# Will this change to a Trainium2 kernel pass its check?

The kernel runs 3 model parts in a row (dcn, ernie, nllbd) on the 8 cores of one Trainium2 chip. It is written with Tile and Bass and kept as a source tree under src/, which a build step joins into one file. The check builds it, runs it in the instruction-level simulator with the race detector on, and compares the outputs with a reference. The source before the change passes.

## The change

~~~diff
--- a/src/dcn/output.py
+++ b/src/dcn/output.py
@@ -18,8 +18,10 @@
         for name in ("yB", "yE"):
             mark = added(k, s, name, banks)
         s.done(mark, k["tmp"], k["bias_sum"], *(k.bank(b) for b in banks))
-def interleave(t):
-    return t.rearrange("t (h p c) -> t h c p", p=128, c=4)
+def in_order(t):
+    return t.rearrange("t (h c p) -> t h p c", c=4, p=128)
+def by_feature(t):
+    return t.rearrange("t (h p c) -> t h p c", p=128, c=4)
 def rows_of_e(k, bank):
     nc, y = k.nc, k["yE"]
     with k.section("rows E", reads=["ident"]) as s:
@@ -28,7 +30,7 @@
             t = nc.tensor.transpose(out[:64, c * 128 : c * 128 + 128], y[:, c, :], k["ident"][:, :])
         turned = s.PE.mark(t)
         s.wait(k.act, turned)
-        copied = s.ACT.mark(nc.scalar.copy(interleave(k["rowsE"][:, :]), out[:64, :512].rearrange("t (h c p) -> t h c p", h=1, c=4)))
+        copied = s.ACT.mark(nc.scalar.copy(by_feature(k["rowsE"][:, :]), in_order(out[:64, :512])))
         s.done(turned, y)
         s.done(copied, bank, k["rowsE"])
 def store_e(k, root):
@@ -45,7 +47,7 @@
                 t = nc.tensor.transpose(out[:n, at : at + 128], y[:, 2 * pair + h, c * n : c * n + n], k["ident"][:, :])
         turned = s.PE.mark(t)
         s.wait(k.act, turned)
-        copied = s.ACT.mark(nc.scalar.copy(interleave(rows[:n, :]), out[:n, :].rearrange("t (h c p) -> t h c p", h=2, c=4)))
+        copied = s.ACT.mark(nc.scalar.copy(by_feature(rows[:n, :]), in_order(out[:n, :])))
         s.done(turned, y)
         s.done(copied, bank, rows)
     first = 256 + wave.first + n * pair
--- a/src/ernie/plan.py
+++ b/src/ernie/plan.py
@@ -42,10 +42,10 @@
             at(12),
             ("sq_yA", "a_qkv", "a_qkv", [128, 8, 256], BF),
             ("rstdA", "a_qkv", "a_qkv", [128, 256], F32),
-            ("csA", "a_qkv", "a_qkv", [128, 2, 256], F32),
+            ("csA", "a_qkv", "a_qkv", [128, 2, 256], BF),
             ("rawA", "a_qkv", "a_qkv", [128, 3, 256], BF),
             ("vTA", "a_qkv", "a_qkv", [128, 256], BF),
-            ("prodA", "a_qkv", "a_qkv", [128, 6, 256], F32),
+            ("prodA", "a_qkv", "a_qkv", [128, 6, 256], BF),
         ),
         (
             at(12),
@@ -78,9 +78,9 @@
         (
             at(8),
             ("rstdB", "a_attn", "a_o", [128, 512], F32),
-            ("csB", "a_attn", "a_o", [128, 2, 512], F32),
+            ("csB", "a_attn", "a_o", [128, 2, 512], BF),
             *((f"rawB{i}", "a_attn", "a_o", [128, 512], BF) for i in range(3)),
-            ("prodB", "a_attn", "a_o", [128, 2, 512], F32),
+            ("prodB", "a_attn", "a_o", [128, 2, 512], BF),
         ),
         (at(8), ("partsB", "a_mlp", "end", [128, 8, 512], BF)),
         (
--- a/src/ernie/tokens.py
+++ b/src/ernie/tokens.py
@@ -1,6 +1,7 @@
 from concourse import mybir
 from src.common import norm
 from src.common.arena import BF
+from src.dcn.output import by_feature, in_order
 ADD, MUL = mybir.AluOpType.add, mybir.AluOpType.mult
 F = mybir.ActivationFunctionType
 def sum_parts(k, w, s, bank):
@@ -46,8 +47,7 @@
             t = nc.tensor.transpose(turned[:n, c * 128 : c * 128 + 128], y1[:, c, :], k["ident"][:, :])
         ready = s.PE.mark(t)
         s.wait(k.act, ready)
-        view = lambda ap, order: ap.rearrange(order, h=2, c=4)
-        copied = s.ACT.mark(nc.scalar.copy(view(out[:, :], "t (h p c) -> t h c p"), view(turned[:n, :], "t (h c p) -> t h c p")))
+        copied = s.ACT.mark(nc.scalar.copy(by_feature(out[:, :]), in_order(turned[:n, :])))
         s.done(ready, y1)
         s.done(copied, bank, out)
 
--- a/src/nllbd/mlp.py
+++ b/src/nllbd/mlp.py
@@ -66,7 +66,7 @@
         s.done(copied, total, turned, y2T, rows)
 def order(k):
     with k.section("y2 order") as s:
-        out = k["y2out"][:, :].rearrange("t (h p c) -> t h c p", h=2, c=4)
-        source = k["root2"][:, :, :].rearrange("t (h c) p -> t h c p", h=2)
+        out = k["y2out"][:, :].rearrange("t (h p c) -> t h p c", h=2, c=4)
+        source = k["root2"][:, :, :].rearrange("t (h c) p -> t h p c", h=2)
         s.done(s.DVE.mark(k.nc.vector.tensor_copy(out, source)), k["y2out"], k["root2"])
 
--- a/src/schedule.py
+++ b/src/schedule.py
@@ -40,30 +40,27 @@
     project.scales(k, A, k.bank(3))
     output.join_rest(k, sums)
     project.wave_a(k, A)
+    project.values(k, A, k.bank(0))
+    attend_a.weights(k, A)
     with exchange.gather(k, k["y_allB"][:, :, :], "b") as send:
         output.add_rest(k, (4, 5))
         send(flat(k["yB"]))
-    root = k.nc.dram_tensor("root0", [8, 64, 512], BF)
-    with exchange.to_root(k, [root[:, :, :]], "r0") as send:
+def ernie(k, stream, beside):
+    with exchange.swap(k, k["partsA"][:, :, :], "a1") as send:
+        attend_a.mix(k, A)
+        share.all_of(k, A, "mix W_o A", "w_o", k["mixA"], (0, 1, 2, 3))
+        send(heads(k["shareA"]))
+    root0 = k.nc.dram_tensor("root0", [8, 64, 512], BF)
+    with exchange.to_root(k, [root0[:, :, :]], "r0") as send:
         output.rows_of_e(k, k.bank(4))
         send([k["rowsE"][:, :]])
-    return root
-def ernie(k, stream, beside):
-    project.values(k, A, k.bank(0))
-    with exchange.swap(k, k["partsA"][:, :, :], "a1") as send:
-        attend_a.weights(k, A)
-        beside("scales p0")
-        attend_a.mix(k, A)
-        beside("p1")
-        share.all_of(k, A, "mix W_o A", "w_o", k["mixA"], (0, 1, 2, 3))
-        send(heads(k["shareA"]))
-    beside("p2 p3 turns fg v m1")
+    beside("p0 scales p1")
     with exchange.gather(k, k["h2_allA"][:, :, :], "a0") as send:
         tokens.out_residual(k, A, k.bank(0))
-        beside("s0")
+        beside("p2")
         tokens.out_norm(k, A, k.bank(1))
         send(flat(k["h2A"]))
-    beside("s1 s2 rA0")
+    beside("fg p3 turns")
     with exchange.swap(k, k["partsA"][:, :, :], "a1") as send:
         for m in range(3):
             both = k.bank(m % 2)
@@ -72,55 +69,55 @@
         k.act.preload_act_table_set(TABLES)
         share.all_of(k, A, "hid W_down A", "w_down", k["hidA"], (0, 1, 0, 1))
         send(heads(k["shareA"]))
-    beside("s3 s4 s5 s6")
+    beside("s0 s1 s2")
     with exchange.gather(k, k["x3_all"][:, :, :], "a0") as send:
         tokens.down_residual(k, A, k.bank(0))
         send(flat(k["odd"]))
-    beside("s7 s8 s9 o0 o1 o2 o3 o4 send_o")
-    root = k.nc.dram_tensor("root1A", [8, 32, 1024], BF)
-    with exchange.to_root(k, [root[:, :, :]], "r1a") as send:
-        tokens.rows(k, A, k.bank(1))
-        send([k["rows1A"][:, :]])
-    return root
-def nllbd(k, beside, root0, root1):
+    beside("v fq s3 s4")
+    return root0
+def nllbd(k, beside, root0):
     mixed, b_v = k["n_mix_all"][:, :, :], k["n_bias"][:, V : V + 1]
-    beside("fq")
     state.start(k)
     state.centred(k, "xn0", 0, gathered=True)
     attend.own(k, (0, 1, 3))
     state.add_bias(k, "xn0", "nllbd_b_o")
     with exchange.gather(k, mixed, "a1") as send:
-        attend.attend(k, "self", k["n_k"], [k["n_v"][:, :]], 96, b_v, (0, 1), True, lambda: beside("x1"))
+        attend.attend(k, "self", k["n_k"], [k["n_v"][:, :]], 96, b_v, (0, 1), True, lambda: None)
         send(k["n_mix"][:, :])
-    beside("h2 send_h2 m2 fc rA1 rA2")
+    beside("s5 s6 m1")
     state.project(k, "xn0", "xn1", "n_o", (0, 1))
     state.centred(k, "xn1", 0)
+    beside("m2 fc")
     attend.cross_query(k, (3, 1))
     state.add_bias(k, "xn1", "nllbd_b_co")
     values = [k["n_cv"][:, i, :] for i in range(3)]
     with exchange.gather(k, mixed, "a0") as send:
-        attend.attend(k, "cross", k["n_ck"], values, 384, k.column["nllbd_b_cv"], (0, 1), False, lambda: beside("g0"))
+        attend.attend(k, "cross", k["n_ck"], values, 384, k.column["nllbd_b_cv"], (0, 1), False, lambda: None)
         send(k["n_mix"][:, :])
-    beside("u0 g1 a0 u1 g2 a1 u2")
-    for _ in exchange.on_root(k):
-        output.store_e(k, root0)
-        k.sp.dma_start(k.outs[1][0:256, :].rearrange("(r t) f -> r t f", r=8), root1[:, :, :])
+    beside("s7 s8 s9 fu")
     state.project(k, "xn1", "xn0", "n_co", (0, 1))
-    beside("a2 fu")
     state.centred(k, "xn0", 0)
     with exchange.swap(k, k["n_parts"][:, :, :], "a1") as send:
         nllbd_mlp.up(k, (0, 3, 1))
         state.add_bias(k, "xn0", "nllbd_b_down")
         nllbd_mlp.share(k, "xn0", (0, 1))
         send(k["n_part"][:, :, :])
-    beside("d0 d1 d2 d3 d4 send_d")
+    beside("o0 o1 o2 o3 o4 send_o")
     root = k["root2"][:, :, :]
     with exchange.gather(k, root, "a0") as send:
         nllbd_mlp.finish(k, (0, 1))
         send(k["y2rows"][:, :])
-    beside("rA3 rB0 rB1")
+    beside("rA0 rA1 rA2 x1 h2 send_h2")
     nllbd_mlp.order(k)
     k.sp.dma_start(k.outs[2][:, :], k["y2out"][:, :])
+    root1 = k.nc.dram_tensor("root1A", [8, 32, 1024], BF)
+    with exchange.to_root(k, [root1[:, :, :]], "r1a") as send:
+        tokens.rows(k, A, k.bank(1))
+        send([k["rows1A"][:, :]])
+    beside("rA3 rB0 g0 u0 g1 a0 u1 g2 a1 u2 a2 d0 d1 d2 d3 d4 send_d rB1 rB2 rB3")
+    for _ in exchange.on_root(k):
+        output.store_e(k, root0)
+        k.sp.dma_start(k.outs[1][0:256, :].rearrange("(r t) f -> r t f", r=8), root1[:, :, :])
     beside("y1")
 def vectors(k):
     with k.section("turn v1", "side", ["ident"]) as s:
@@ -132,11 +129,10 @@
     pieces = {piece: lambda name=name: nllbd_weights.fold(k, name, k.bank(3)) for piece, name in folds.items()}
     pieces["fg"] = lambda: weights.fold(k, ["w_gate", "w_up"], "ernie_g_m")
     return pieces | {"v": lambda: vectors(k), "m1": lambda: memory.turn(k, (4, 5)), "m2": lambda: memory.project(k, (6, 7))}
-def finish(k, beside):
+def finish(k):
     root = k["root1B"][:, :, :]
     with exchange.to_root(k, [root], "r1b", lambda dst, r: dst[:, r, :]) as send:
         send([k["rows1B"][:, :]])
-    beside("rB2 rB3")
     for _ in exchange.on_root(k):
         k.sp.dma_start(k.outs[1][256:768, :].rearrange("(r t) f -> t r f", r=8), root)
 def run(tc, ins, outs):
@@ -147,14 +143,13 @@
         with exchange.gather(k, k["y_allA"][:, :, :], "a0") as send:
             sums = layers.run(k, stream)
             send(flat(k["yA"]))
-        root0 = between(k, stream, sums)
+        between(k, stream, sums)
         pieces = wave_b.pieces(k, stream.rank) | other_pieces(k)
         def beside(names):
             for name in names.split():
                 pieces.pop(name.replace("_", " "))()
-        root1 = ernie(k, stream, beside)
-        nllbd(k, beside, root0, root1)
-        finish(k, beside)
+        nllbd(k, beside, ernie(k, stream, beside))
+        finish(k)
         assert not pieces, pieces
     k.arena.close()
 
~~~

## Review

The change reorders sections in src/schedule.py, turns csA, prodA, csB and prodB to BF, and rewrites copy views. Which files does src/ hold?

~~~text
$ wc -l src/*
     1 src/NAME
   206 src/build.py
    55 src/common/arena.py
    31 src/common/columns.py
    38 src/common/consts.py
    60 src/common/exchange.py
    18 src/common/kernel.py
     7 src/common/layout.py
    24 src/common/norm.py
    34 src/common/order.py
    21 src/common/pairs.py
    12 src/common/softmax.py
    27 src/common/stream.py
     9 src/common/views.py
     8 src/dcn/config.py
    70 src/dcn/cross.py
    30 src/dcn/deep.py
    17 src/dcn/flow.py
    79 src/dcn/layers.py
    59 src/dcn/load.py
    58 src/dcn/norm.py
    52 src/dcn/output.py
    57 src/dcn/plain.py
    28 src/dcn/plan.py
    58 src/ernie/attend_a.py
    60 src/ernie/attend_b.py
    29 src/ernie/config.py
    23 src/ernie/mlp.py
   113 src/ernie/plan.py
   116 src/ernie/project.py
    47 src/ernie/share.py
    22 src/ernie/tables.py
    52 src/ernie/tokens.py
    56 src/ernie/wave_b.py
    23 src/ernie/weights.py
     9 src/main.py
   112 src/nllbd/attend.py
    10 src/nllbd/config.py
    43 src/nllbd/memory.py
    71 src/nllbd/mlp.py
    61 src/nllbd/plan.py
    49 src/nllbd/state.py
    39 src/nllbd/weights.py
   159 src/schedule.py
  2153 total
~~~

The listing shows 44 files, 43 of them .py, with src/schedule.py at 159 lines holding the order of pieces. In what order do the sections stand before the change, and which piece names are in use?

~~~text
$ cat -n src/schedule.py | sed -n '1,80p'
1	from src.common import columns, consts, exchange
2	from src.common.arena import BF, Arena
3	from src.common.kernel import Kernel
4	from src.common.stream import Stream
5	from src.common.views import flat, heads, own_tokens
6	from src.dcn import layers, load, output
7	from src.dcn import plan as dcn_plan
8	from src.dcn.config import COLUMNS
9	from src.ernie import attend_a, mlp, project, share, tables, tokens, wave_b, weights
10	from src.ernie import plan as ernie_plan
11	from src.ernie.config import A
12	from src.nllbd import attend, memory, state
13	from src.nllbd import mlp as nllbd_mlp
14	from src.nllbd import plan as nllbd_plan
15	from src.nllbd import weights as nllbd_weights
16	from src.nllbd.config import OWN, SHARED, V
17	STAGES = ["start", "dcn", "a_qkv", "a_attn", "a_o", "a_mlp", "a_down", "n_self", "n_cross", "n_mlp", "end"]
18	TOTAL = 207 * 1024
19	TABLES = "natural_log_exp_and_others"
20	NLLB_CHUNKS = {"n_c": ("cq", "ck", "cv"), "n_qkv": ("q", "k", "v")}
21	def open_kernel(tc, ins, outs):
22	    constants, end = consts.plan(203 * 1024, 158 * 1024, "start", "end")
23	    tables = []
24	    for name, wide, rows_at, turned in (("v0", 4, 162, "dcn"), ("v1", 4, 140, "a_down"), ("v2", 1, 141, "a_down")):
25	        table, end = columns.plan(end, name, wide, rows_at * 1024, turned)
26	        tables.append(table)
27	    return Kernel(tc, ins, outs, Arena(tc, [dcn_plan.plan(), ernie_plan.plan(), nllbd_plan.plan(), constants, *tables], STAGES, TOTAL))
28	def stream_on(k, stream):
29	    chunks = lambda *names: [nllbd_weights.loads(k, name, NLLB_CHUNKS.get(name)) for name in names]
30	    stream.issue("ernie", weights.others(k), 2)
31	    with k.section("fetch v1") as s:
32	        columns.fetch(k, s, "v1", SHARED, k.sp)
33	        columns.fetch(k, s, "v2", OWN, k.sp)
34	    memory.fetch(k, k.sp)
35	    stream.issue("nllbd", chunks("n_c", "n_qkv", "n_o", "n_co", "n_up", "n_down"), 1)
36	def between(k, stream, sums):
37	    weights.fold(k, ["w_k", "w_v"], "ernie_g_a")
38	    own_tokens(k, stream.rank, A)
39	    stream_on(k, stream)
40	    project.scales(k, A, k.bank(3))
41	    output.join_rest(k, sums)
42	    project.wave_a(k, A)
43	    with exchange.gather(k, k["y_allB"][:, :, :], "b") as send:
44	        output.add_rest(k, (4, 5))
45	        send(flat(k["yB"]))
46	    root = k.nc.dram_tensor("root0", [8, 64, 512], BF)
47	    with exchange.to_root(k, [root[:, :, :]], "r0") as send:
48	        output.rows_of_e(k, k.bank(4))
49	        send([k["rowsE"][:, :]])
50	    return root
51	def ernie(k, stream, beside):
52	    project.values(k, A, k.bank(0))
53	    with exchange.swap(k, k["partsA"][:, :, :], "a1") as send:
54	        attend_a.weights(k, A)
55	        beside("scales p0")
56	        attend_a.mix(k, A)
57	        beside("p1")
58	        share.all_of(k, A, "mix W_o A", "w_o", k["mixA"], (0, 1, 2, 3))
59	        send(heads(k["shareA"]))
60	    beside("p2 p3 turns fg v m1")
61	    with exchange.gather(k, k["h2_allA"][:, :, :], "a0") as send:
62	        tokens.out_residual(k, A, k.bank(0))
63	        beside("s0")
64	        tokens.out_norm(k, A, k.bank(1))
65	        send(flat(k["h2A"]))
66	    beside("s1 s2 rA0")
67	    with exchange.swap(k, k["partsA"][:, :, :], "a1") as send:
68	        for m in range(3):
69	            both = k.bank(m % 2)
70	            mlp.products(k, A, m, both[:, :256], both[:, 256:])
71	            mlp.activate(k, A, m, both[:, :256], both[:, 256:])
72	        k.act.preload_act_table_set(TABLES)
73	        share.all_of(k, A, "hid W_down A", "w_down", k["hidA"], (0, 1, 0, 1))
74	        send(heads(k["shareA"]))
75	    beside("s3 s4 s5 s6")
76	    with exchange.gather(k, k["x3_all"][:, :, :], "a0") as send:
77	        tokens.down_residual(k, A, k.bank(0))
78	        send(flat(k["odd"]))
79	    beside("s7 s8 s9 o0 o1 o2 o3 o4 send_o")
80	    root = k.nc.dram_tensor("root1A", [8, 32, 1024], BF)
~~~

The listing gave src/common/arena.py 55 lines; a context line of the diff shows src/ernie/tokens.py importing BF from it. How does the arena place tiles, and what does it do when a tile is opened or closed out of the planned order?

~~~text
$ cat -n src/common/arena.py | sed -n '1,55p'
1	from math import prod
2	from concourse import mybir
3	BF, F32 = mybir.dt.bfloat16, mybir.dt.float32
4	KB = 1024
5	SIZE = {BF: 2, F32: 4}
6	class Arena:
7	    def __init__(self, tc, plans, stages, total):
8	        self.nc, self.stage = tc.nc, {s: i for i, s in enumerate(stages)}
9	        self.base = -(-self.nc.sbuf_base // 32) * 32
10	        self.guard = self.nc.sbuf_tensor("arena", [128, total], mybir.dt.uint8)
11	        self.guard.__enter__()
12	        self.plan, self.placed, self.total = {}, {}, total
13	        for plan in plans:
14	            for name, entry in plan.items():
15	                assert name not in self.plan, name
16	                self.plan[name] = entry
17	        self.check()
18	        self.banks = {}
19	    def span(self, name):
20	        first, last, offset, shape, dtype = self.plan[name]
21	        return self.stage[first], self.stage[last], offset, offset + prod(shape[1:]) * SIZE[dtype]
22	    def check(self):
23	        spans = sorted(((self.span(n), n) for n in self.plan), key=lambda x: x[0][2])
24	        for i, ((a0, a1, lo, hi), name) in enumerate(spans):
25	            assert lo % 32 == 0 and hi <= self.total, (name, lo, hi)
26	            for (b0, b1, low, _), other in spans[i + 1 :]:
27	                if low >= hi:
28	                    break
29	                assert a1 < b0 or b1 < a0, f"{name} and {other} share bytes from {low} in stages {max(a0, b0)}..{min(a1, b1)}"
30	    def __getitem__(self, name):
31	        if name not in self.placed:
32	            _, _, offset, shape, dtype = self.plan[name]
33	            self.placed[name] = self.nc.alloc_sbuf_tensor_at(name, shape, dtype, offset=self.base + offset)
34	        return self.placed[name]
35	    def pair(self, i):
36	        if not self.banks:
37	            for name in (0, 1, 2, 3, 4, 6):
38	                self.banks[name] = self.nc.alloc_psum_tensor(f"bank{name}", [128, 512 if name < 4 else 1024], F32)
39	        return self.banks[i][:, :]
40	    def bank(self, i):
41	        at = 512 * (i % 2)
42	        return self.pair(i) if i < 4 else self.pair(i - i % 2)[:, at : at + 512]
43	    def close(self):
44	        self.guard.__exit__(None, None, None)
45	def follow(offset, *entries):
46	    plan = {}
47	    for name, first, last, shape, dtype in entries:
48	        plan[name] = (first, last, offset, shape, dtype)
49	        offset += -(-prod(shape[1:]) * SIZE[dtype] // 32) * 32
50	    return plan, offset
51	def blocks(*all_blocks):
52	    plan = {}
53	    for offset, *entries in all_blocks:
54	        plan |= follow(offset, *entries)[0]
55	    return plan
~~~

The arena places tiles at fixed offsets, and check() compares planned stages, not the order of emission, so reordered sections could touch bytes of a tile still live. How do sections order and wait on their accesses in src/common/order.py?

~~~text
$ cat -n src/common/order.py | sed -n '1,34p'
1	ENGINES = ("pe", "act", "dve", "pool", "sp")
2	class Line:
3	    def __init__(self, tc, name):
4	        self.name, self.sem, self.count = name, tc.alloc_semaphore(name), 0
5	    def mark(self, inst, by=1):
6	        inst.then_inc(self.sem, by)
7	        self.count += by
8	        return self, self.count
9	class Section:
10	    def __init__(self, k, name, lines, reads):
11	        self.k, self.name, self.lines, self.reads = k, name, lines, reads
12	        self.listed, self.waited = {}, {}
13	        for engine in ENGINES:
14	            setattr(self, engine.upper(), lines[engine])
15	    def __enter__(self):
16	        assert not any(line.count for line in self.k.every_line), "sections do not nest"
17	        self.critical = self.k.tc.tile_critical(name=self.name, done=self.listed)
18	        self.critical.__enter__()
19	        return self
20	    def wait(self, engine, mark):
21	        line, value = mark
22	        if self.waited.get((id(engine), line.name), 0) < value:
23	            self.waited[id(engine), line.name] = value
24	            engine.wait_ge(line.sem, value)
25	    def done(self, mark, *tensors):
26	        line, value = mark
27	        whole = [getattr(t, "tensor", t).ap() for t in tensors]
28	        self.listed.setdefault((line.sem, value), []).extend(whole)
29	    def __exit__(self, *failure):
30	        for line in self.k.every_line:
31	            if line.count:
32	                self.listed.setdefault((line.sem, line.count), []).extend((self.k[t] if isinstance(t, str) else t).ap() for t in self.reads)
33	                line.count = 0
34	        return self.critical.__exit__(*failure)
~~~

The first part of src/schedule.py shows the old order up to the first x3_all gather. What is the old order in nllbd, finish and run?

~~~text
$ cat -n src/schedule.py | sed -n '80,159p'
80	    root = k.nc.dram_tensor("root1A", [8, 32, 1024], BF)
81	    with exchange.to_root(k, [root[:, :, :]], "r1a") as send:
82	        tokens.rows(k, A, k.bank(1))
83	        send([k["rows1A"][:, :]])
84	    return root
85	def nllbd(k, beside, root0, root1):
86	    mixed, b_v = k["n_mix_all"][:, :, :], k["n_bias"][:, V : V + 1]
87	    beside("fq")
88	    state.start(k)
89	    state.centred(k, "xn0", 0, gathered=True)
90	    attend.own(k, (0, 1, 3))
91	    state.add_bias(k, "xn0", "nllbd_b_o")
92	    with exchange.gather(k, mixed, "a1") as send:
93	        attend.attend(k, "self", k["n_k"], [k["n_v"][:, :]], 96, b_v, (0, 1), True, lambda: beside("x1"))
94	        send(k["n_mix"][:, :])
95	    beside("h2 send_h2 m2 fc rA1 rA2")
96	    state.project(k, "xn0", "xn1", "n_o", (0, 1))
97	    state.centred(k, "xn1", 0)
98	    attend.cross_query(k, (3, 1))
99	    state.add_bias(k, "xn1", "nllbd_b_co")
100	    values = [k["n_cv"][:, i, :] for i in range(3)]
101	    with exchange.gather(k, mixed, "a0") as send:
102	        attend.attend(k, "cross", k["n_ck"], values, 384, k.column["nllbd_b_cv"], (0, 1), False, lambda: beside("g0"))
103	        send(k["n_mix"][:, :])
104	    beside("u0 g1 a0 u1 g2 a1 u2")
105	    for _ in exchange.on_root(k):
106	        output.store_e(k, root0)
107	        k.sp.dma_start(k.outs[1][0:256, :].rearrange("(r t) f -> r t f", r=8), root1[:, :, :])
108	    state.project(k, "xn1", "xn0", "n_co", (0, 1))
109	    beside("a2 fu")
110	    state.centred(k, "xn0", 0)
111	    with exchange.swap(k, k["n_parts"][:, :, :], "a1") as send:
112	        nllbd_mlp.up(k, (0, 3, 1))
113	        state.add_bias(k, "xn0", "nllbd_b_down")
114	        nllbd_mlp.share(k, "xn0", (0, 1))
115	        send(k["n_part"][:, :, :])
116	    beside("d0 d1 d2 d3 d4 send_d")
117	    root = k["root2"][:, :, :]
118	    with exchange.gather(k, root, "a0") as send:
119	        nllbd_mlp.finish(k, (0, 1))
120	        send(k["y2rows"][:, :])
121	    beside("rA3 rB0 rB1")
122	    nllbd_mlp.order(k)
123	    k.sp.dma_start(k.outs[2][:, :], k["y2out"][:, :])
124	    beside("y1")
125	def vectors(k):
126	    with k.section("turn v1", "side", ["ident"]) as s:
127	        columns.turn(k, s, "v1", k.bank(3))
128	        columns.turn(k, s, "v2", k.bank(2))
129	    attend.clear(k)
130	def other_pieces(k):
131	    folds = {"fc": "n_c", "fq": "n_qkv", "fu": "n_up"}
132	    pieces = {piece: lambda name=name: nllbd_weights.fold(k, name, k.bank(3)) for piece, name in folds.items()}
133	    pieces["fg"] = lambda: weights.fold(k, ["w_gate", "w_up"], "ernie_g_m")
134	    return pieces | {"v": lambda: vectors(k), "m1": lambda: memory.turn(k, (4, 5)), "m2": lambda: memory.project(k, (6, 7))}
135	def finish(k, beside):
136	    root = k["root1B"][:, :, :]
137	    with exchange.to_root(k, [root], "r1b", lambda dst, r: dst[:, r, :]) as send:
138	        send([k["rows1B"][:, :]])
139	    beside("rB2 rB3")
140	    for _ in exchange.on_root(k):
141	        k.sp.dma_start(k.outs[1][256:768, :].rearrange("(r t) f -> t r f", r=8), root)
142	def run(tc, ins, outs):
143	    k = open_kernel(tc, ins, outs)
144	    with tc.manual_schedule():
145	        stream = Stream(k)
146	        k.act.preload_act_table_set(TABLES)
147	        with exchange.gather(k, k["y_allA"][:, :, :], "a0") as send:
148	            sums = layers.run(k, stream)
149	            send(flat(k["yA"]))
150	        root0 = between(k, stream, sums)
151	        pieces = wave_b.pieces(k, stream.rank) | other_pieces(k)
152	        def beside(names):
153	            for name in names.split():
154	                pieces.pop(name.replace("_", " "))()
155	        root1 = ernie(k, stream, beside)
156	        nllbd(k, beside, root0, root1)
157	        finish(k, beside)
158	        assert not pieces, pieces
159	    k.arena.close()
~~~

Waits within a section come from Line counts; between sections Tile takes the done list. What do the wave_b pieces do?

~~~text
$ cat -n src/ernie/wave_b.py | sed -n '1,56p'
1	from src.common import exchange
2	from src.common.views import flat, heads, own_tokens
3	from src.dcn import output
4	from src.ernie import attend_b, mlp, project, share, tokens
5	from src.ernie.config import A, B
6	def projections(k, rank):
7	    def scales():
8	        own_tokens(k, rank, B)
9	        project.scales(k, B, k.bank(3))
10	    def chunk(c):
11	        if c < 4:
12	            project.chunk_product(k, B, c, k.bank(4 + c))
13	        if 0 < c < 4:
14	            project.chunk_swap(k, B, c - 1, k.bank(3 + c))
15	        if c > 1:
16	            project.chunk_turn(k, B, c - 2, k.bank(2 + c))
17	    def last():
18	        project.chunk_turn(k, B, 3, k.bank(7))
19	        chunk(4)
20	        project.values(k, B, k.bank(3))
21	    return {"scales": scales, "turns": last} | {f"p{c}": lambda c=c: chunk(c) for c in range(4)}
22	def attention(k):
23	    return {f"s{n}": lambda n=n: attend_b.piece(k, B, n) for n in range(attend_b.PIECES)}
24	def shared(k, prefix, name, weight, act):
25	    banks = lambda i: (4, 5) if i % 2 == 0 else (6, 7)
26	    def product(i):
27	        if i < 4:
28	            share.products(k, B, name, weight, k[act], (2 * i, 2 * i + 1), banks(i))
29	        if i:
30	            share.evacuate(k, B, (2 * i - 2, 2 * i - 1), banks(i - 1))
31	    def send():
32	        with exchange.swap(k, k["partsB"][:, :, :], "b") as send:
33	            send(heads(k["shareB"]))
34	    return {f"{prefix}{i}": lambda i=i: product(i) for i in range(5)} | {f"send {prefix}": send}
35	def residual(k):
36	    def send():
37	        with exchange.gather(k, k["h2_allB"][:, :, :], "b") as send:
38	            send(flat(k["h2B"]))
39	    return {"x1": lambda: tokens.out_residual(k, B, k.bank(2)), "h2": lambda: tokens.out_norm(k, B, k.bank(2)), "send h2": send}
40	def feed_forward(k):
41	    banks = lambda m: (k.bank(4), k.bank(5)) if m % 2 == 0 else (k.bank(6), k.bank(7))
42	    pieces = {}
43	    for m in range(3):
44	        pieces[f"g{m}"] = lambda m=m: mlp.products(k, B, m, banks(m)[0], None)
45	        pieces[f"u{m}"] = lambda m=m: mlp.products(k, B, m, None, banks(m)[1])
46	        pieces[f"a{m}"] = lambda m=m: mlp.activate(k, B, m, *banks(m))
47	    return pieces
48	def rows_of_y0(k):
49	    one = lambda wave, pair: lambda: output.rows_of(k, wave, pair, k.bank(3), pair % 2, "side")
50	    return {f"r{wave.name}{pair}": one(wave, pair) for wave in (A, B) for pair in range(4)}
51	def last(k):
52	    tokens.down_residual(k, B, k.bank(2))
53	    tokens.rows(k, B, k.bank(2))
54	def pieces(k, rank):
55	    out = projections(k, rank) | attention(k) | shared(k, "o", "mix W_o B", "w_o", "mixB") | residual(k)
56	    return out | rows_of_y0(k) | feed_forward(k) | shared(k, "d", "hid W_down B", "w_down", "hidB") | {"y1": lambda: last(k)}
~~~

The wave_b lines show pieces with banks and stream b. Which offsets and stage intervals do the tiles of src/ernie/plan.py take?

~~~text
$ cat -n src/ernie/plan.py | sed -n '1,78p'
1	from src.common.arena import BF, F32, KB, blocks
2	W, B_WORK, A_WORK, KEEP = 64 * KB, 94 * KB, 142 * KB, 175 * KB
3	def weights():
4	    return blocks(
5	        (
6	            W,
7	            ("w_q", "dcn", "a_attn", [128, 8, 256], BF),
8	            ("w_k", "dcn", "a_attn", [128, 8, 128], BF),
9	            ("w_v", "dcn", "a_attn", [128, 8, 128], BF),
10	            ("w_o", "dcn", "n_self", [128, 2, 1024], BF),
11	            ("w_gate", "dcn", "n_cross", [128, 8, 384], BF),
12	            ("w_up", "dcn", "n_cross", [128, 8, 384], BF),
13	            ("w_down", "dcn", "n_mlp", [128, 3, 1024], BF),
14	        ),
15	        (
16	            KEEP,
17	            ("tab", "dcn", "a_o", [128, 2, 768], BF),
18	            ("y_allA", "start", "n_cross", [128, 8, 256], BF),
19	            ("y_allB", "dcn", "end", [128, 8, 512], BF),
20	        ),
21	        (A_WORK, ("turn_rows", "start", "dcn", [128, 2, 6, 64], BF), ("turn_dup", "start", "dcn", [128, 2, 6, 64, 2], BF)),
22	        (198 * KB, *((f"rows0_{i}", "a_o", "end", [128, 1024], BF) for i in range(2))),
23	        (
24	            0,
25	            ("root1B", "end", "end", [64, 8, 1024], BF),
26	        ),
27	    )
28	def wave_a():
29	    at = lambda kb: A_WORK + int(kb * KB)
30	    return blocks(
31	        (
32	            at(0),
33	            ("kA", "a_qkv", "n_self", [128, 256], BF),
34	            ("vA", "a_qkv", "n_self", [128, 2, 128], BF),
35	            ("qA", "a_qkv", "a_attn", [128, 2, 256], BF),
36	            ("x0A", "a_qkv", "a_o", [128, 8, 32], BF),
37	            ("x1A", "a_o", "a_down", [128, 8, 32], F32),
38	            ("partsA", "a_qkv", "a_down", [128, 8, 256], BF),
39	            ("h2_allA", "a_attn", "a_mlp", [128, 8, 256], BF),
40	        ),
41	        (
42	            at(12),
43	            ("sq_yA", "a_qkv", "a_qkv", [128, 8, 256], BF),
44	            ("rstdA", "a_qkv", "a_qkv", [128, 256], F32),
45	            ("csA", "a_qkv", "a_qkv", [128, 2, 256], F32),
46	            ("rawA", "a_qkv", "a_qkv", [128, 3, 256], BF),
47	            ("vTA", "a_qkv", "a_qkv", [128, 256], BF),
48	            ("prodA", "a_qkv", "a_qkv", [128, 6, 256], F32),
49	        ),
50	        (
51	            at(12),
52	            ("pA", "a_attn", "a_attn", [128, 768], BF),
53	            ("pTA", "a_attn", "a_attn", [128, 768], BF),
54	            ("statA", "a_attn", "a_attn", [128, 2, 4], F32),
55	            ("mixA", "a_attn", "a_o", [128, 2, 256], BF),
56	        ),
57	        (
58	            at(17),
59	            ("shareA", "a_o", "a_down", [128, 8, 8, 32], BF),
60	            ("sqA", "a_o", "a_o", [128, 8, 32], BF),
61	            ("rA", "a_o", "a_o", [128, 32], F32),
62	            ("h2A", "a_o", "a_mlp", [128, 8, 32], BF),
63	            *((f"{n}A{i}", "a_mlp", "a_mlp", [128, 256], F32) for n in ("th", "g") for i in range(2)),
64	            ("hidA", "a_mlp", "a_down", [128, 3, 256], BF),
65	        ),
66	        (
67	            at(30),
68	            ("y1A", "a_down", "n_self", [128, 8, 32], BF),
69	            ("odd", "a_down", "n_self", [128, 8, 16], BF),
70	            ("rows1A", "a_down", "end", [32, 1024], BF),
71	        ),
72	    )
73	def wave_b():
74	    at = lambda kb: B_WORK + int(kb * KB)
75	    return blocks(
76	        (at(0), ("sq_yB", "a_attn", "a_attn", [128, 8, 512], BF)),
77	        (at(0), ("shareB", "n_self", "end", [128, 8, 8, 64], BF)),
78	        (
~~~

The plan shows y_allA, w_gate and w_up planned only to n_cross and y1A to n_self, while uses of these four now move later, so later tenants matter. Which tiles does src/nllbd/plan.py place from n_self on, and at which offsets?

~~~text
$ cat -n src/nllbd/plan.py | sed -n '1,61p'
1	from src.common.arena import BF, F32, KB, blocks
2	STATE = [128, 8, 96]
3	def plan():
4	    return blocks(
5	        (
6	            0,
7	            ("n_c", "a_qkv", "n_cross", [128, 3, 8, 128], BF),
8	            ("n_qkv", "a_qkv", "n_self", [128, 3, 8, 128], BF),
9	            ("n_o", "a_qkv", "n_self", [128, 8, 1024], BF),
10	            ("n_co", "a_qkv", "n_cross", [128, 8, 1024], BF),
11	            ("n_up", "a_qkv", "n_mlp", [128, 8, 512], BF),
12	            ("n_down", "a_qkv", "n_mlp", [128, 4, 1024], BF),
13	        ),
14	        (
15	            190 * KB,
16	            ("mem_rows", "a_qkv", "a_o", [128, 3, 1024], BF),
17	        ),
18	        (64 * KB, ("memT", "a_o", "n_self", [128, 8, 384], BF)),
19	        (
20	            196 * KB,
21	            ("n_ck", "a_qkv", "n_cross", [128, 384], BF),
22	            ("n_cv", "a_qkv", "n_cross", [128, 3, 128], BF),
23	            ("n_bias", "a_qkv", "n_mlp", [128, 8], F32),
24	            ("n_q", "a_qkv", "n_cross", [128, 2, 96], BF),
25	        ),
26	        (
27	            155 * KB,
28	            ("xn0", "n_self", "n_mlp", STATE, F32),
29	            ("xn1", "n_self", "n_mlp", STATE, F32),
30	            ("n_cent", "n_self", "n_mlp", STATE, BF),
31	            ("n_t", "n_self", "n_mlp", [128, 4, 96], F32),
32	            ("n_vT", "n_self", "n_self", [128, 96], BF),
33	            ("n_xb", "n_self", "n_mlp", STATE, BF),
34	            ("n_sq", "n_self", "n_mlp", STATE, BF),
35	        ),
36	        (
37	            60 * KB,
38	            ("x3_all", "a_down", "n_self", [128, 8, 128], BF),
39	            ("n_mix_all", "n_self", "n_cross", [128, 8, 96], BF),
40	        ),
41	        (
42	            167 * KB + 512,
43	            ("n_p", "n_self", "n_cross", [96, 2, 384], BF),
44	            ("n_pT", "n_self", "n_cross", [128, 6, 96], BF),
45	            ("n_k", "n_self", "n_self", [128, 96], BF),
46	            ("n_v", "n_self", "n_self", [96, 128], BF),
47	            ("n_stat", "n_self", "n_cross", [96, 4], F32),
48	            ("n_mix", "n_self", "n_cross", [128, 96], BF),
49	            ("n_r", "n_self", "n_mlp", [128, 96], F32),
50	        ),
51	        (
52	            144 * KB,
53	            ("n_parts", "n_cross", "n_mlp", STATE, BF),
54	            ("n_hid", "n_mlp", "n_mlp", [128, 4, 96], BF),
55	            ("n_part", "n_mlp", "n_mlp", STATE, BF),
56	            ("y2T", "n_mlp", "n_mlp", [128, 96], BF),
57	            ("y2rows", "n_mlp", "n_mlp", [96, 128], BF),
58	            ("root2", "n_mlp", "end", [96, 8, 128], BF),
59	            ("y2out", "n_mlp", "end", [96, 1024], BF),
60	        ),
61	    )
~~~

n_r ends below 172 KB, clear of y1A. The change puts add_rest with banks 4 and 5 between attend_a.weights and attend_a.mix. Which banks and tiles do weights and mix use, and what do they carry between them?

~~~text
$ cat -n src/ernie/attend_a.py | sed -n '1,58p'
1	from src.common import softmax
2	from src.common.arena import BF
3	WIDTH, BASE = (128, 256), (0, 256)
4	def weights(k, w):
5	    nc, q, keys, p, stat = k.nc, k["qA"], k["kA"], k["pA"], k["statA"]
6	    top, total = stat[:, 0, :], stat[:, 1, :]
7	    with k.section("softmax A", w.chain, ["ident", "causal"]) as s:
8	        scored = []
9	        for i in range(2):
10	            bank, n = k.bank(i), WIDTH[i]
11	            for h in range(2):
12	                nc.tensor.matmul(bank[:, h * n : h * n + n], lhsT=q[:, h, i * 128 : i * 128 + 128], rhs=keys[:, :n], start=h == 0, stop=False)
13	                mm = nc.tensor.matmul(bank[:, h * n + n - 128 : h * n + n], lhsT=k["ident"][:, :], rhs=k["causal"][:, :], start=False, stop=h == 1)
14	            scored.append(s.PE.mark(mm))
15	        summed = []
16	        for i in range(2):
17	            n = WIDTH[i]
18	            s.wait(k.dve, scored[i])
19	            found = softmax.peak(k, s, k.bank(i)[:, : 2 * n].rearrange("p (h r) -> p h r", h=2), top[:, 2 * i : 2 * i + 2])
20	            s.wait(k.act, found)
21	            for h in range(2):
22	                at, row = BASE[i] + h * n, 2 * i + h
23	                mark = softmax.exps(k, s, k.bank(i)[:, h * n : h * n + n], p[:, at : at + n], top[:, row : row + 1], total[:, row : row + 1])
24	            summed.append(mark)
25	            s.done(mark, k.bank(i))
26	        for i in range(2):
27	            n = WIDTH[i]
28	            s.wait(k.dve, summed[i])
29	            inverse = softmax.inverse(k, s, total[:, 2 * i : 2 * i + 2])
30	            s.wait(k.dve, inverse)
31	            for h in range(2):
32	                at, row = BASE[i] + h * n, 2 * i + h
33	                weighed = softmax.weigh(k, s, p[:, at : at + n], total[:, row : row + 1])
34	        s.done(scored[1], q, keys)
35	        s.done(weighed, p, stat)
36	def mix(k, w):
37	    nc, v, p, pT, out = k.nc, k["vA"], k["pA"], k["pTA"], k["mixA"]
38	    with k.section("mix A", w.chain, ["ident"]) as s:
39	        turned = k.bank(2).bitcast(BF)
40	        for j in range(6):
41	            t = nc.tensor.transpose(turned[:, j * 128 : j * 128 + 128], p[:, j * 128 : j * 128 + 128], k["ident"][:, :])
42	        ready = s.PE.mark(t)
43	        s.wait(k.dve, ready)
44	        copied = s.DVE.mark(nc.vector.tensor_copy(pT[:, :], turned[:, :768]))
45	        s.wait(k.pe, copied)
46	        bank = k.bank(3)
47	        for h in range(2):
48	            nc.tensor.matmul(bank[:, h * 256 : h * 256 + 128], lhsT=v[:, 0, :], rhs=pT[:, h * 128 : h * 128 + 128], start=True, stop=True)
49	            for j in range(2):
50	                at = 256 + h * 256 + j * 128
51	                mm = nc.tensor.matmul(bank[:, h * 256 + 128 : h * 256 + 256], lhsT=v[:, j, :], rhs=pT[:, at : at + 128], start=j == 0, stop=j == 1)
52	        mixed = s.PE.mark(mm)
53	        s.wait(k.dve, mixed)
54	        sent = s.DVE.mark(nc.vector.tensor_copy(out[:, :, :].rearrange("p h t -> p (h t)"), bank))
55	        s.done(ready, p)
56	        s.done(copied, k.bank(2))
57	        s.done(mixed, v, pT)
58	        s.done(sent, out, bank)
~~~

attend_a.weights uses banks 0 and 1, so add_rest in banks 4 and 5 is clear of it. The new order puts s5 to s9 between nllbd steps. Which banks, tiles and chain does src/ernie/attend_b.py use, and what lives across pieces?

~~~text
$ cat -n src/ernie/attend_b.py | sed -n '1,60p'
1	from src.common import softmax
2	from src.common.arena import BF
3	STEPS = [(h, i) for h in range(2) for i in range(2, 6)]
4	PIECES = len(STEPS) + 2
5	def scores(k, w, s, n):
6	    nc = k.nc
7	    h, i = STEPS[n]
8	    keys, bank = (i + 1) * 128, k.arena.pair(4 if n % 2 == 0 else 6)
9	    q, first = k["qB"][:, h, (i - 2) * 128 : (i - 1) * 128], min(keys, 512)
10	    nc.tensor.matmul(bank[:, :256], lhsT=q, rhs=k["kA"][:, :], start=True, stop=False)
11	    nc.tensor.matmul(bank[:, 256:first], lhsT=q, rhs=k["kB"][:, : first - 256], start=False, stop=keys > 512)
12	    if keys > 512:
13	        nc.tensor.matmul(bank[:, 512:keys], lhsT=q, rhs=k["kB"][:, 256 : keys - 256], start=True, stop=False)
14	    mark = s.PE.mark(nc.tensor.matmul(bank[:, keys - 128 : keys], lhsT=k["ident"][:, :], rhs=k["causal"][:, :], start=False, stop=True))
15	    s.done(mark, k["qB"], k["kA"], k["kB"])
16	    return bank, keys, mark
17	def mix(k, w, s, n):
18	    h, i = STEPS[n]
19	    for j in range(i + 1):
20	        value = k["vA"][:, j, :] if j < 2 else k["vB"][:, j - 2, :]
21	        mm = k.nc.tensor.matmul(k.bank(2)[:, (i - 2) * 128 : (i - 1) * 128], lhsT=value, rhs=k[f"pTB{n % 2}"][:, j * 128 : j * 128 + 128], start=j == 0, stop=j == i)
22	    mark = s.PE.mark(mm)
23	    s.done(mark, k[f"pTB{n % 2}"], k["vA"], k["vB"], k.bank(2))
24	    return h, i, mark
25	def piece(k, w, n):
26	    nc, reads = k.nc, ["ident"] + ["causal"] * (n < 8)
27	    with k.section(f"attend B{n}", w.chain, reads if n < 9 else []) as s:
28	        if n < 8:
29	            bank, keys, scored = scores(k, w, s, n)
30	        if 0 < n < 9:
31	            last = n - 1
32	            blocks, p, pT, total = STEPS[last][1] + 1, k[f"pB{last % 2}"], k[f"pTB{last % 2}"], k[f"statB{last % 2}"][:, 1:2]
33	            inverse = softmax.inverse(k, s, total)
34	            s.wait(k.dve, inverse)
35	            weighed = softmax.weigh(k, s, p[:, : blocks * 128], total)
36	            s.wait(k.pe, weighed)
37	            turned = k.bank(3).bitcast(BF)
38	            for j in range(blocks):
39	                t = nc.tensor.transpose(turned[:, j * 128 : j * 128 + 128], p[:, j * 128 : j * 128 + 128], k["ident"][:, :])
40	            ready = s.PE.mark(t)
41	            s.done(ready, p)
42	            s.done(weighed, k[f"statB{last % 2}"])
43	        if n > 1:
44	            h, i, mixed = mix(k, w, s, n - 2)
45	        if n < 8:
46	            p, stat = k[f"pB{n % 2}"], k[f"statB{n % 2}"]
47	            s.wait(k.dve, scored)
48	            found = softmax.peak(k, s, bank[:, :keys], stat[:, 0:1])
49	        if 0 < n < 9:
50	            engine, line, copy = (k.act, s.ACT, nc.scalar.copy) if n % 2 else (k.dve, s.DVE, nc.vector.tensor_copy)
51	            s.wait(engine, ready)
52	            copied = line.mark(copy(pT[:, : blocks * 128], turned[:, : blocks * 128]))
53	            s.done(copied, k.bank(3), pT)
54	        if n < 8:
55	            s.wait(k.act, found)
56	            summed = softmax.exps(k, s, bank[:, :keys], p[:, :keys], stat[:, 0:1], stat[:, 1:2])
57	            s.done(summed, bank, p, stat)
58	        if n > 1 and i == 5:
59	            s.wait(k.act, mixed)
60	            s.done(s.ACT.mark(nc.scalar.copy(k["mixB"][:, h, :], k.bank(2))), k["mixB"], k.bank(2))
~~~

attend_b fills bank 2 slice by slice in pieces s2 to s5 and copies it at s5, and the new order puts v, which passes bank 2 to columns.turn, between s2 and s3. Which columns of that bank does turn overwrite?

~~~text
$ cat -n src/common/columns.py | sed -n '1,31p'
1	from src.common.arena import BF, F32
2	def plan(offset, table, wide, rows_at, turned):
3	    n = 24
4	    tensors = {f"{table}_rows": ("start", turned, rows_at, [n, 128 * wide], BF)}
5	    tensors[f"{table}_cols"] = ("start", "end", offset, [128, n, wide], F32)
6	    tensors[f"{table}_bf"] = ("start", "end", offset + 96 * wide, [128, n, wide], BF)
7	    return tensors, offset + (96 + 64) * wide
8	def fetch(k, s, table, names, queue):
9	    rows, cols, exact, at = k[f"{table}_rows"], k[f"{table}_cols"], k[f"{table}_bf"], 0
10	    width = rows.shape[1]
11	    line = k.line(f"fetch_{table}")
12	    for name in names:
13	        n = k.ins[name].shape[0] // width
14	        mark = line.mark(queue.dma_start(rows[at : at + n, :], k.ins[name].rearrange("(k p) -> k p", p=width)), 16)
15	        k.column[name], k.column_bf[name] = (t[:, at : at + n, :].rearrange("p n c -> p (n c)") for t in (cols, exact))
16	        at += n
17	    k.rows[table] = at
18	    s.done(mark, rows)
19	    return mark
20	def turn(k, s, table, bank):
21	    nc, rows, cols, exact, n = k.nc, k[f"{table}_rows"], k[f"{table}_cols"], k[f"{table}_bf"], k.rows[table]
22	    wide = cols.shape[2]
23	    turned = bank.bitcast(BF)[:, : wide * 32].rearrange("p (c n) -> p n c", c=wide)[:, :n, :]
24	    for c in range(wide):
25	        ready = s.PE.mark(nc.tensor.transpose(turned[:, :, c], rows[:n, c::wide], k["ident"][:n, :n]))
26	    s.wait(k.dve, ready)
27	    nc.vector.tensor_copy(cols[:, :n, :], turned)
28	    copied = s.DVE.mark(nc.vector.tensor_copy(exact[:, :n, :], turned))
29	    s.done(ready, rows)
30	    s.done(copied, cols, exact, bank)
31	    return copied
~~~

attend_b.py keeps bank 2 across pieces. Does the run report wrong values from columns.turn in bank 2 between s2 and s3?

## Verdict

1. The change reorders pieces, stores cs and prod in BF and rewrites views. The weighty move is v: formerly before s0, now between s2 and s3 ("s0 s1 s2", then "v fq s3 s4").
2. attend_b.py line 21 writes bank 2 by slices: s2 mixes step 0 into F32 columns 0 to 127, and s3 to s5 write the next three slices. Lines 58 to 60 copy the whole bank to mixB at s5.
3. Now vectors() calls columns.turn for v2 with bank 2. columns.py lines 23 to 28 transpose into its first BF columns (wide is 1), overwriting the start of step 0's slice. The done lists order the accesses but restore nothing. s5 copies bias bits as attention sums for the first tokens of head 0, which W_o carries into wave B's output.
4. Closed: add_rest in banks 4 and 5 is clear of attend_a.weights (banks 0 and 1). y1A starts at 172 KB and odd follows it, both past n_r. Bank 3 is consumed within each attend_b piece.
5. Open: BF rounding of cs and prod, and the tolerance. The bits are bf16 pairs in the same bank tensor, so wrong values is likelier than a bad read or NaN.

Forecast: wrong values.

## The check

~~~text
tile_stack_dcn_ernie_nllbd.py: 41 modules, 1929 lines
Relative error of output 0 in the simulator: 2.633e-03
Relative error of output 1 in the simulator: 3.943e-02
Relative error of output 2 in the simulator: 5.530e-03
E   AssertionError: relative error 3.942708e-02 > 2e-2 in output 1
E   assert 0.03942708224371064 < 0.02
1 failed
~~~

## Finding the cause

The run reports output 1 at 3.94e-2 against 2e-2, with outputs 0 and 2 small, as bank 2 of wave B would give. Left open were the BF rounding and the tolerance; fg, now standing between p2 and p3, has not been looked at. Does the fold in src/ernie/weights.py touch a bank?

~~~text
$ cat -n src/ernie/weights.py | sed -n '1,23p'
1	from concourse import mybir
2	from src.common.layout import mapped_rows, plain_rows
3	MUL = mybir.AluOpType.mult
4	def mapped(k, name):
5	    t = k[name]
6	    return t, [(t[:, chunks, :], source) for chunks, source in mapped_rows(k.ins["ernie_" + name])]
7	def plain(k, name):
8	    return k[name], [(k[name][:, :, :], plain_rows(k.ins["ernie_" + name]))]
9	def attention(k):
10	    return [mapped(k, name) for name in ("w_q", "w_k", "w_v")]
11	def others(k):
12	    return [plain(k, "w_o"), mapped(k, "w_gate"), mapped(k, "w_up"), plain(k, "w_down")]
13	def fold_in(k, s, name, gain, landed=()):
14	    w = k[name]
15	    for mark in landed:
16	        s.wait(k.dve, mark)
17	    for kk in range(8):
18	        done = s.DVE.mark(k.nc.vector.tensor_scalar(w[:, kk, :], w[:, kk, :], k.column[gain][:, kk : kk + 1], None, MUL))
19	    s.done(done, w)
20	def fold(k, names, gain, chain="side"):
21	    with k.section(f"fold {names[0]}", chain, ["v0_cols"]) as s:
22	        for name in names:
23	            fold_in(k, s, name, gain)
~~~

The cure may lie in the bank or in the place of v; the current schedule is needed. Between which pieces does v stand now, and which bank 1 users surround it?

~~~text
$ cat -n src/schedule.py | sed -n '49,128p'
49	    with exchange.swap(k, k["partsA"][:, :, :], "a1") as send:
50	        attend_a.mix(k, A)
51	        share.all_of(k, A, "mix W_o A", "w_o", k["mixA"], (0, 1, 2, 3))
52	        send(heads(k["shareA"]))
53	    root0 = k.nc.dram_tensor("root0", [8, 64, 512], BF)
54	    with exchange.to_root(k, [root0[:, :, :]], "r0") as send:
55	        output.rows_of_e(k, k.bank(4))
56	        send([k["rowsE"][:, :]])
57	    beside("p0 scales p1")
58	    with exchange.gather(k, k["h2_allA"][:, :, :], "a0") as send:
59	        tokens.out_residual(k, A, k.bank(0))
60	        beside("p2")
61	        tokens.out_norm(k, A, k.bank(1))
62	        send(flat(k["h2A"]))
63	    beside("fg p3 turns")
64	    with exchange.swap(k, k["partsA"][:, :, :], "a1") as send:
65	        for m in range(3):
66	            both = k.bank(m % 2)
67	            mlp.products(k, A, m, both[:, :256], both[:, 256:])
68	            mlp.activate(k, A, m, both[:, :256], both[:, 256:])
69	        k.act.preload_act_table_set(TABLES)
70	        share.all_of(k, A, "hid W_down A", "w_down", k["hidA"], (0, 1, 0, 1))
71	        send(heads(k["shareA"]))
72	    beside("s0 s1 s2")
73	    with exchange.gather(k, k["x3_all"][:, :, :], "a0") as send:
74	        tokens.down_residual(k, A, k.bank(0))
75	        send(flat(k["odd"]))
76	    beside("v fq s3 s4")
77	    return root0
78	def nllbd(k, beside, root0):
79	    mixed, b_v = k["n_mix_all"][:, :, :], k["n_bias"][:, V : V + 1]
80	    state.start(k)
81	    state.centred(k, "xn0", 0, gathered=True)
82	    attend.own(k, (0, 1, 3))
83	    state.add_bias(k, "xn0", "nllbd_b_o")
84	    with exchange.gather(k, mixed, "a1") as send:
85	        attend.attend(k, "self", k["n_k"], [k["n_v"][:, :]], 96, b_v, (0, 1), True, lambda: None)
86	        send(k["n_mix"][:, :])
87	    beside("s5 s6 m1")
88	    state.project(k, "xn0", "xn1", "n_o", (0, 1))
89	    state.centred(k, "xn1", 0)
90	    beside("m2 fc")
91	    attend.cross_query(k, (3, 1))
92	    state.add_bias(k, "xn1", "nllbd_b_co")
93	    values = [k["n_cv"][:, i, :] for i in range(3)]
94	    with exchange.gather(k, mixed, "a0") as send:
95	        attend.attend(k, "cross", k["n_ck"], values, 384, k.column["nllbd_b_cv"], (0, 1), False, lambda: None)
96	        send(k["n_mix"][:, :])
97	    beside("s7 s8 s9 fu")
98	    state.project(k, "xn1", "xn0", "n_co", (0, 1))
99	    state.centred(k, "xn0", 0)
100	    with exchange.swap(k, k["n_parts"][:, :, :], "a1") as send:
101	        nllbd_mlp.up(k, (0, 3, 1))
102	        state.add_bias(k, "xn0", "nllbd_b_down")
103	        nllbd_mlp.share(k, "xn0", (0, 1))
104	        send(k["n_part"][:, :, :])
105	    beside("o0 o1 o2 o3 o4 send_o")
106	    root = k["root2"][:, :, :]
107	    with exchange.gather(k, root, "a0") as send:
108	        nllbd_mlp.finish(k, (0, 1))
109	        send(k["y2rows"][:, :])
110	    beside("rA0 rA1 rA2 x1 h2 send_h2")
111	    nllbd_mlp.order(k)
112	    k.sp.dma_start(k.outs[2][:, :], k["y2out"][:, :])
113	    root1 = k.nc.dram_tensor("root1A", [8, 32, 1024], BF)
114	    with exchange.to_root(k, [root1[:, :, :]], "r1a") as send:
115	        tokens.rows(k, A, k.bank(1))
116	        send([k["rows1A"][:, :]])
117	    beside("rA3 rB0 g0 u0 g1 a0 u1 g2 a1 u2 a2 d0 d1 d2 d3 d4 send_d rB1 rB2 rB3")
118	    for _ in exchange.on_root(k):
119	        output.store_e(k, root0)
120	        k.sp.dma_start(k.outs[1][0:256, :].rearrange("(r t) f -> r t f", r=8), root1[:, :, :])
121	    beside("y1")
122	def vectors(k):
123	    with k.section("turn v1", "side", ["ident"]) as s:
124	        columns.turn(k, s, "v1", k.bank(3))
125	        columns.turn(k, s, "v2", k.bank(2))
126	    attend.clear(k)
127	def other_pieces(k):
128	    folds = {"fc": "n_c", "fq": "n_qkv", "fu": "n_up"}
~~~

state.start and centred run between s4 and s5, centred with a bank argument. Does src/nllbd/state.py touch bank 2 in any section between s2 and s5 or s6 and s9?

~~~text
$ cat -n src/nllbd/state.py | sed -n '1,49p'
1	from concourse import mybir
2	from src.common import norm
3	from src.common.layout import chunk_columns
4	from src.nllbd.config import EPS, N
5	ADD = mybir.AluOpType.add
6	def start(k):
7	    nc, x3 = k.nc, k["x3_all"]
8	    with k.section("x3") as s:
9	        source = x3[:, 0:6, :].rearrange("p r (c t) -> p c r t", c=8)
10	        out = k["xn0"][:, :, :].rearrange("p c (r t) -> p c r t", r=6)
11	        s.done(s.DVE.mark(nc.vector.tensor_copy(out, source)), k["xn0"], x3)
12	def centred(k, x, bank, gathered=False):
13	    x3 = k["x3_all"]
14	    act = (lambda c: x3[:, 0:6, c * 16 : c * 16 + 16]) if gathered else (lambda c: k["n_xb"][:, c, :])
15	    mean = k.bank(bank)[:, :N]
16	    with k.section("ln centre", reads=["mean1024"]) as s:
17	        ready, squared = norm.centre(k, s, k[x], act, k["n_cent"], k["n_sq"], mean)
18	        s.done(ready[1], k[x], mean, x3 if gathered else k["n_xb"], k["n_cent"])
19	        s.done(squared[1], k["n_sq"], k["n_cent"])
20	def scale(k, s, bank):
21	    var = k.bank(bank)[:, :N]
22	    summed = norm.mean(k, s, var, lambda c: k["n_sq"][:, c, :])
23	    ln, exp = norm.rsqrt(k, s, k["n_r"][:, :], var, EPS, summed)
24	    s.done(summed, k["n_sq"])
25	    s.done(ln, k.bank(bank))
26	    s.done(exp, k["n_r"])
27	    return exp
28	def add_bias(k, x, bias):
29	    nc, t, b = k.nc, k[x], k.column[bias]
30	    with k.section(f"add {bias}", reads=["v1_cols"]) as s:
31	        s.done(s.DVE.mark(nc.vector.tensor_tensor(t[:, :, :], t[:, :, :], b[:, :].unsqueeze(2).broadcast_to([128, 8, N]), ADD)), t)
32	def project(k, x, new, w, banks):
33	    nc, mix, old, out, xb = k.nc, k["n_mix_all"], k[x], k[new], k["n_xb"]
34	    with k.section(f"project {w}") as s:
35	        for half in range(2):
36	            bank = k.bank(banks[half])
37	            for j in range(4):
38	                c = 4 * half + j
39	                for kk in range(8):
40	                    mm = nc.tensor.matmul(bank[:, j * N : j * N + N], lhsT=k[w][:, kk, chunk_columns(c)], rhs=mix[:, kk, :], start=kk == 0, stop=kk == 7)
41	            ready = s.PE.mark(mm)
42	            cs = slice(4 * half, 4 * half + 4)
43	            s.wait(k.dve, ready)
44	            added = s.DVE.mark(nc.vector.tensor_tensor(out[:, cs, :], bank[:, : 4 * N].rearrange("p (c t) -> p c t", c=4), old[:, cs, :], ADD))
45	            s.wait(k.act, added)
46	            copied = s.ACT.mark(nc.scalar.copy(xb[:, cs, :], out[:, cs, :]))
47	            s.done(added, bank, out, old)
48	        s.done(ready, k[w], mix)
49	        s.done(copied, xb, out)
~~~

schedule.py line 76 puts v after s2 and before s3, ahead of the s5 copy on line 87; centred, scale and project in state.py take their banks as arguments, and line 18 of weights.py scales w in place with no bank. Does moving the v2 transposes to bank 1 bring output 1 within 2e-2?

The message names output 1 at 3.94e-2 against 2e-2. In attend_b.py line 21, piece s2 leaves the attention sums of step 0 in F32 columns 0 to 127 of bank 2; the copy to mixB on line 60 comes at s5. The change moved v from before s0 to schedule.py line 76, "v fq s3 s4", so vectors() runs in between. Its line 125 hands bank 2 to columns.turn, whose transposes write the first BF columns of that bank. The done lists order these accesses, but nothing restores the sums, so s5 copies bits of the nllbd vectors to mixB for the first tokens of head 0. W_o and the later wave B sections carry them to output 1.

~~~diff
--- a/src/schedule.py
+++ b/src/schedule.py
@@ -122,7 +122,7 @@
 def vectors(k):
     with k.section("turn v1", "side", ["ident"]) as s:
         columns.turn(k, s, "v1", k.bank(3))
-        columns.turn(k, s, "v2", k.bank(2))
+        columns.turn(k, s, "v2", k.bank(1))
     attend.clear(k)
 def other_pieces(k):
     folds = {"fc": "n_c", "fq": "n_qkv", "fu": "n_up"}
~~~

The check likely passes: bank 1 holds nothing between the wave A down projection and attend.own, v keeps its new place, and output 1 likely falls well under 2e-2, with outputs 0 and 2 about as before.

~~~text
tile_stack_dcn_ernie_nllbd.py: 41 modules, 1929 lines
Relative error of output 0 in the simulator: 2.633e-03
Relative error of output 1 in the simulator: 4.375e-03
Relative error of output 2 in the simulator: 5.530e-03
1 passed
~~~

## Why

In src/ernie/attend_b.py, piece s2 writes the first slice of head 0's attention sums into F32 columns 0 to 127 of bank 2, and the copy to mixB follows at s5. The change placed v between s2 and s3 in src/schedule.py. There vectors() passed bank 2 to columns.turn for v2, whose transpose writes that bank's first BF columns, over sums not yet copied. Output 1 failed at 3.94e-2 against 2e-2. With bank 1 for v2 as the one line altered and v left in place, output 1 came to 4.375e-3 and the check passed, which isolates the shared bank. Bank 2 carries sums from s2 to the copy at s5: v2's transpose into it between s2 and s3 failed, while it held before s0, or in bank 1 between s2 and s3.

Read before the verdict: src/schedule.py:1-80, src/common/arena.py:1-55, src/common/order.py:1-34, src/schedule.py:80-159, src/ernie/wave_b.py:1-56, src/ernie/plan.py:1-78, src/nllbd/plan.py:1-61, src/ernie/attend_a.py:1-58, src/ernie/attend_b.py:1-60, src/common/columns.py:1-31.
